# Will this change to a Trainium2 kernel pass its check?

The kernel runs 4 model parts in a row (deberta, fastc, griffin, zamba) on the 8 cores of one Trainium2 chip. It is written with Tile and Bass and kept as a source tree under src/, which a build step joins into one file. The check builds it, runs it in the instruction-level simulator with the race detector on, and compares the outputs with a reference. The source before the change passes.

## The change

~~~diff
--- a/src/common/fold.py
+++ b/src/common/fold.py
@@ -1,6 +1,6 @@
 from src.common.kit import BF, F32
 from src.common.taps import diagonals
-BANKS = (5, 6)
+BANKS = (4, 5)
 def gains(k, name, n, col):
     diag = k.sb(name, [128, n, 128], BF)
     diagonals(k, diag[:], 128, col)
--- a/src/common/softmax.py
+++ b/src/common/softmax.py
@@ -33,7 +33,7 @@
         del jobs[:per_step]
 def scores(k, banks, u):
     ps, q, key = banks.take([128, 1024], F32), u.q(), u.key()
-    warm.on(k, ps[:, :512], 1)
+    warm.on(k, ps[:, :512], 2)
     for lo, hi in ((0, 512), (512, KEYS)):
         k.nc.tensor.matmul(ps[:, lo:hi], lhsT=q, rhs=key[:, lo:hi], start=True, stop=True)
     return ps[:, :KEYS]
--- a/src/fastc/plan.py
+++ b/src/fastc/plan.py
@@ -54,5 +54,5 @@
         Load("f_qkv", [128, KD, c], pieces, "d.end", "f.qkv"), whole("f_wo", [64, 8, D], wo, "d.end", "f.out"),
         whole("f_pw1", [128, KD, 1024], tiles("w_pw1"), "d.end", "f.conv"), whole("f_pw2", [128, KD, D], tiles("w_pw2"), "d.end", "f.conv"),
     ]
-    return ffn(1, "d.out", "f.ffn1") + mid + ffn(2, "d.end", "f.ffn2")
+    return ffn(1, "d.out", "f.ffn1") + mid + ffn(2, "f.qkv", "f.ffn2")
 
--- a/src/griffin/mlp.py
+++ b/src/griffin/mlp.py
@@ -40,7 +40,7 @@
     add_up(k, ps[:], k[f"g_got{half}"])
     k.nc.vector.tensor_tensor(out=y2T[:, here], in0=ps[:], in1=k["g_x1"][:, here], op=ALU.add)
 def rows(k):
-    ps, out = k.ps(6, [128, 4, 128], BF), k.sb("g_rows", [128, 4, 128])
+    ps, out = k.ps(2, [128, 4, 128], BF), k.sb("g_rows", [128, 4, 128])
     for a in range(4):
         k.nc.tensor.transpose(ps[:, a, :], k["y2T"][:, a * 128 : (a + 1) * 128], k["ident"][:])
     k.nc.vector.tensor_copy(out=out[:], in_=ps[:])
--- a/src/schedule.py
+++ b/src/schedule.py
@@ -47,20 +47,20 @@
     d_output.run(k)
     d_mlp.run(k, lambda: f_inputs.build(k))
     z_inputs.patterns(k)
-def build_later_layers(k):
-    g_inputs.build(k)
+def before_griffin(k):
+    k.idle(4)
     z_inputs.build(k)
 def fastc(k):
     y0 = export.rows(k, 0, 96, 768)
     f_qkv.expect(k, y0)
-    f_ffn.first(k, lambda: build_later_layers(k))
+    f_ffn.first(k, lambda: g_inputs.build(k))
     f_qkv.run(k)
     f_attention.run(k)
     export.store(k, 0, y0)
     f_output.run(k)
     f_conv.run(k)
     g_inputs.fold_weights(k)
-    f_ffn.second(k, lambda: k.idle(4))
+    f_ffn.second(k, lambda: before_griffin(k))
     g_inproj.expect(k)
     f_tail.run(k)
 def griffin(k):
@@ -94,6 +94,7 @@
     z_inproj.project(k)
     z_inproj.residual(k)
     z_inproj.convolution(k)
+    z_ssd.prepare(k)
     g_mlp.finish(k, 1)
     k.window.deliver(g_mlp.rows(k)[:])
     k.idle(8)
@@ -102,7 +103,8 @@
     z_ssd.run(k)
     z_output.residual_rows(k)
     z_output.squares(k)
-    z_output.project(k)
+    for t in range(2):
+        z_output.project(k, t)
     z_output.norm_factors(k)
     k.open(*y3)
     for t in range(2):
--- a/src/zamba/output.py
+++ b/src/zamba/output.py
@@ -5,7 +5,8 @@
 from src.zamba.config import D, EPS, HEADS, INNER, TOKENS
 TT, OWN, N = TOKENS // 128, D // 8, 512
 def expect(k, root):
-    k.open(root, got=k.sb("z_got", [128, 8, TT * OWN])[:], ss=k.sb("zo_ss8", [8, TOKENS], F32)[:])
+    k.t["z_gots"] = [k.sb("z_got", [128, 8, OWN]) for _ in range(TT)]
+    k.open(root, **{f"got{t}": got[:] for t, got in enumerate(k["z_gots"])}, ss=k.sb("zo_ss8", [8, TOKENS], F32)[:])
 def residual_rows(k):
     ps, x = k.ps(6, [128, TT, OWN], BF), k.sb("z_xrows", [128, TT, OWN])
     for t in range(TT):
@@ -14,21 +15,19 @@
     k.nc.vector.tensor_copy(out=x[:], in_=ps[:])
 def squares(k):
     k.window.post("ss", rms.own_squares(k, "zo", 6, [m[:] for m in k["z_mgs"]])[:], repeat="R p t -> S (R p) t")
-def project(k):
+def project(k, t):
     nc, mo = k.nc, k["z_mo"]
-    banks, part = Banks(k, [0, 1, 2, 3]), k.sb("z_part", [128, 8, TT, OWN])
+    banks, part = Banks(k, [0, 1, 2, 3]), k.sb("z_part", [128, 8, OWN])
     for c in range(D // N):
-        w = k.stream.get(f"z_wo{c // 2}")
-        for t in range(TT):
-            ps = banks.take([128, N], F32)
-            for h in range(HEADS):
-                nc.tensor.matmul(ps[:], lhsT=mo[:, h, t * 128 : (t + 1) * 128], rhs=w[:, h, c % 2 * N : (c % 2 + 1) * N], start=h == 0, stop=h == HEADS - 1)
-            out, src = part[:, 2 * c : 2 * c + 2, t, :], ps[:].rearrange("p (s f) -> p s f", s=2)
-            if t:
-                nc.scalar.copy(out=out, in_=src)
-            else:
-                nc.vector.tensor_copy(out=out, in_=src)
-    k.window.post("got", part[:].rearrange("p s t f -> p (s t f)"), rearrange="R p (S n) -> S p R n")
+        w, ps = k.stream.get(f"z_wo{c // 2}"), banks.take([128, N], F32)
+        for h in range(HEADS):
+            nc.tensor.matmul(ps[:], lhsT=mo[:, h, t * 128 : (t + 1) * 128], rhs=w[:, h, c % 2 * N : (c % 2 + 1) * N], start=h == 0, stop=h == HEADS - 1)
+        out, src = part[:, 2 * c : 2 * c + 2, :], ps[:].rearrange("p (s f) -> p s f", s=2)
+        if c % 2:
+            nc.scalar.copy(out=out, in_=src)
+        else:
+            nc.vector.tensor_copy(out=out, in_=src)
+    k.window.post(f"got{t}", part[:], rearrange="R p S f -> S p R f")
 def norm_factors(k):
     ps, r = k.ps(7, [128, TT], F32), k.sb("z_rstd", [128, TT], F32)
     for t in range(TT):
@@ -37,7 +36,7 @@
     k.nc.gpsimd.tensor_tensor(out=r[:], in0=r[:], in1=k["neghalf"][:].broadcast_to([128, TT]), op=ALU.pow)
 def finish(k, t):
     ps, out = k.ps(t, [128, OWN], F32), k.sb("y3", [128, OWN])
-    add_up(k, ps[:], k["z_got"][:, :, t * OWN : (t + 1) * OWN])
+    add_up(k, ps[:], k["z_gots"][t])
     k.nc.vector.scalar_tensor_tensor(out=out[:], in0=ps[:], scalar=k["z_rstd"][:, t : t + 1], in1=k["z_xrows"][:, t, :], op0=ALU.mult, op1=ALU.add)
     return out
 
--- a/src/zamba/plan.py
+++ b/src/zamba/plan.py
@@ -8,16 +8,16 @@
 def spans():
     s = Span
     out = [
-        s("z_h", KB * ROW, "g.in", "z.ssd"), s("z_ss8", 2 * ROW, "g.in", "z.proj"), s("z_x", 2 * ROW, "z.proj", "z.out"), s("z_wf", KB * COLS * 2, "g.in", "z.ssd"), s("z_gains", 2 * KB * 256, "f.ffn1", "z.ssd"),
-        s("z_diag", TAPS * TILES * 256, "f.ffn1", "z.conv"), s("z_mask", 384 * 2, "d.end", "z.ssd"), s("z_sel", HEADS * 512, "d.end", "z.ssd"), s("z_one", 4 * TOKENS, "d.end", "z.ssd"),
-        s("z_negA", 4, "f.ffn1", "z.ssd"), s("z_skip", 4 * HEADS, "f.ffn1", "z.ssd"), s("z_skip16", 2 * HEADS, "d.in", "f.ffn1"),
+        s("z_h", KB * ROW, "g.in", "z.ssd"), s("z_ss8", 2 * ROW, "g.in", "z.proj"), s("z_x", 2 * ROW, "z.proj", "z.out"), s("z_wf", KB * COLS * 2, "g.in", "z.ssd"), s("z_gains", 2 * KB * 256, "f.ffn2", "z.ssd"),
+        s("z_diag", TAPS * TILES * 256, "f.ffn2", "z.conv"), s("z_mask", 384 * 2, "d.end", "z.ssd"), s("z_sel", HEADS * 512, "d.end", "z.ssd"), s("z_one", 4 * TOKENS, "d.end", "z.ssd"),
+        s("z_negA", 4, "f.ffn2", "z.ssd"), s("z_skip", 4 * HEADS, "f.ffn2", "z.ssd"), s("z_skip16", 2 * HEADS, "d.in", "f.ffn2"),
         s("z_gz", HEADS * ROW, "z.conv", "z.ssd"), s("z_t", 2 * ROW, "z.conv", copies=3), s("z_u", TILES * (TOKENS + PAD + 1) * 2, "z.proj", "z.conv"),
-        s("z_uc", TILES * ROW, "z.conv", "z.ssd"), s("z_dt", 2 * ROW, "z.proj", "z.ssd", copies=3), s("z_run", 64, "z.ssd"),
+        s("z_uc", TILES * ROW, "z.conv", "z.ssd"), s("z_dt", 2 * ROW, "z.proj", "z.ssd", copies=3), s("z_run", 64, "z.conv", "z.ssd"),
         s("z_G", 384 * 2, "z.ssd"), s("z_fade", 384 * 2, "z.ssd", copies=4), s("z_link", 384 * 2, "z.ssd", copies=2),
         s("z_vd", 2 * HEADS * 256, "z.ssd"), s("z_mg", 2 * ROW, "z.ssd", copies=8), s("z_mo", HEADS * ROW, "z.ssd", "z.out"),
-        s("z_part", FT * ROW, "z.out"), s("z_xrows", 2 * ROW, "z.ssd", "z.end"), s("z_rstd", 8, "z.out", "z.end"), s("y3", ROW, "z.end", copies=2), s("z_got", 16 * ROW, "z.proj", "z.end"), s("zo_ss8", 2 * ROW, "z.proj", "z.end"),
+        s("z_part", FT // 2 * ROW, "z.out", copies=2), s("z_xrows", 2 * ROW, "z.ssd", "z.end"), s("z_rstd", 8, "z.out", "z.end"), s("y3", ROW, "z.end", copies=2), s("z_got", 8 * ROW, "z.proj", "z.end", copies=2), s("zo_ss8", 2 * ROW, "z.proj", "z.end"),
     ]
-    out += Columns.spans("z_cols", 16 + TAPS * TILES + HEADS + 2, "d.in", "f.ffn1", "z.end")
+    out += Columns.spans("z_cols", 16 + TAPS * TILES + HEADS + 2, "d.in", "f.ffn2", "z.end")
     return out + rms.spans("z", TOKENS, "g.end", "z.ssd") + rms.spans("zo", TOKENS, "z.ssd", "z.end")
 def columns(k):
     def v(name):
--- a/src/zamba/ssd.py
+++ b/src/zamba/ssd.py
@@ -4,7 +4,7 @@
 BLOCKS = ((0, 0, 256), (1, 256, 128))
 def token_columns(k):
     dt, run = k["z_dts"]
-    ps, cols = k.ps(6, [128, 2, 2 * HEADS], F32), k.sb("z_run", [128, 2, 2 * HEADS], F32)
+    ps, cols = k.ps(3, [128, 2, 2 * HEADS], F32), k.sb("z_run", [128, 2, 2 * HEADS], F32)
     for b in range(2):
         for i, t in enumerate((run, dt)):
             k.nc.tensor.transpose(ps[:, b, i * HEADS : (i + 1) * HEADS], t[:, b * 128 : (b + 1) * 128], k["ident32"][:HEADS, :HEADS])
@@ -20,23 +20,27 @@
         for h in range(HEADS):
             k.nc.vector.tensor_scalar(out=vd[:, b, h, :], in0=ps[:, h, :], scalar1=cols[:, b, HEADS + h : HEADS + h + 1], scalar2=None, op0=ALU.mult)
     return vd
-def fades(k, cols):
-    nc, banks, out = k.nc, Banks(k, [0, 1]), []
-    run = k["z_dts"][1]
-    for h in range(HEADS):
-        ps, fade = banks.take([128, 384], F32), k.sb("z_fade", [128, 384])
+def prepare(k):
+    nc, run = k.nc, k["z_dts"][1]
+    k.t["z_cols3"], k.t["z_spreads"] = token_columns(k), []
+    for h, bank in enumerate((0, 1, 6, 7)):
+        ps = k.ps(bank, [128, 384], F32)
         for b, lo, n in BLOCKS:
             nc.tensor.matmul(ps[:, lo : lo + n], lhsT=k["z_sel"][:, h, :], rhs=run[:, TOKENS - n :], start=b == 0, stop=False, skip_group_check=True)
         nc.tensor.matmul(ps[:], lhsT=k["ident"][:], rhs=k["z_mask"][:], start=False, stop=True, skip_group_check=True)
+        k["z_spreads"].append(ps)
+def fades(k, cols):
+    out = []
+    for h, ps in enumerate(k["z_spreads"]):
+        fade = k.sb("z_fade", [128, 384])
         for b, lo, n in BLOCKS:
-            nc.scalar.activation(out=fade[:, lo : lo + n], in_=ps[:, lo : lo + n], func=AF.Exp, bias=cols[:, b, h : h + 1], scale=1.0)
+            k.nc.scalar.activation(out=fade[:, lo : lo + n], in_=ps[:, lo : lo + n], func=AF.Exp, bias=cols[:, b, h : h + 1], scale=1.0)
         out.append(fade)
     return out
 def run(k):
-    nc, uc = k.nc, k["z_uc"]
-    cols = token_columns(k)
+    nc, uc, cols = k.nc, k["z_uc"], k["z_cols3"]
     put, get = uc[:, HEADS, :], uc[:, HEADS + 1, :]
-    ps, G = k.ps(7, [128, 384], F32), k.sb("z_G", [128, 384])
+    ps, G = k.ps(2, [128, 384], F32), k.sb("z_G", [128, 384])
     for b, lo, n in BLOCKS:
         nc.tensor.matmul(ps[:, lo : lo + n], lhsT=put[:, b * 128 : (b + 1) * 128], rhs=get[:, TOKENS - n :], start=True, stop=True)
     nc.vector.tensor_copy(out=G[:], in_=ps[:])
~~~

## Review

The diff moves banks, tile lifetimes, the build order in src/schedule.py and splits the zamba output post. In which order do the phases, windows, idle calls and builds stand in src/schedule.py?

~~~text
$ cat -n src/schedule.py | sed -n '1,80p'
1	from contextlib import ExitStack
2	from src.common import consts, export, mlp, warm
3	from src.common.arena import Arena
4	from src.common.kit import AF, ALU, Kit, ds
5	from src.common.stream import Stream
6	from src.deberta import attention as d_attention
7	from src.deberta import inputs as d_inputs
8	from src.deberta import mlp as d_mlp
9	from src.deberta import output as d_output
10	from src.deberta import plan as d_plan
11	from src.deberta import qkv as d_qkv
12	from src.deberta.config import STAGES as D_STAGES
13	from src.fastc import attention as f_attention
14	from src.fastc import conv as f_conv
15	from src.fastc import ffn as f_ffn
16	from src.fastc import inputs as f_inputs
17	from src.fastc import output as f_output
18	from src.fastc import plan as f_plan
19	from src.fastc import qkv as f_qkv
20	from src.fastc import tail as f_tail
21	from src.fastc.config import STAGES as F_STAGES
22	from src.griffin import channels as g_channels
23	from src.griffin import inproj as g_inproj
24	from src.griffin import inputs as g_inputs
25	from src.griffin import mlp as g_mlp
26	from src.griffin import output as g_output
27	from src.griffin import plan as g_plan
28	from src.griffin import recurrent as g_recurrent
29	from src.griffin.config import STAGES as G_STAGES
30	from src.zamba import inproj as z_inproj
31	from src.zamba import inputs as z_inputs
32	from src.zamba import output as z_output
33	from src.zamba import plan as z_plan
34	from src.zamba import ssd as z_ssd
35	from src.zamba.config import STAGES as Z_STAGES
36	STAGES = D_STAGES + F_STAGES + G_STAGES + Z_STAGES
37	def load_inputs(k):
38	    d_inputs.load(k)
39	    f_inputs.load(k)
40	    g_inputs.load(k)
41	    z_inputs.load(k)
42	def deberta(k):
43	    d_inputs.turn_x(k)
44	    d_qkv.first(k)
45	    d_attention.run(k)
46	    f_inputs.patterns(k)
47	    d_output.run(k)
48	    d_mlp.run(k, lambda: f_inputs.build(k))
49	    z_inputs.patterns(k)
50	def build_later_layers(k):
51	    g_inputs.build(k)
52	    z_inputs.build(k)
53	def fastc(k):
54	    y0 = export.rows(k, 0, 96, 768)
55	    f_qkv.expect(k, y0)
56	    f_ffn.first(k, lambda: build_later_layers(k))
57	    f_qkv.run(k)
58	    f_attention.run(k)
59	    export.store(k, 0, y0)
60	    f_output.run(k)
61	    f_conv.run(k)
62	    g_inputs.fold_weights(k)
63	    f_ffn.second(k, lambda: k.idle(4))
64	    g_inproj.expect(k)
65	    f_tail.run(k)
66	def griffin(k):
67	    y1 = export.rows(k, 1, 96, 512)
68	    z_inputs.fold_weights(k)
69	    g_inproj.gather(k)
70	    g_channels.expect(k, y1, **z_inproj.destinations(k))
71	    g_inproj.prepare(k)
72	    k.idle(6)
73	    parts = [g_inproj.project(k, half) for half in range(2)]
74	    k.window.deliver(k["y1"][:])
75	    k.table(AF.Exp)
76	    k.idle(4)
77	    sums = [g_recurrent.gates(k, half, banks) for half, banks in enumerate(((0, 1, 2), (3, 4, 7)))]
78	    for half in range(2):
79	        g_recurrent.scan(k, half, sums[half], *parts[half])
80	    for half in range(2):
~~~

src/schedule.py line 3 gave src/common/arena.py as the likely home of the Span placement. How are spans placed, and what decides whether two tiles share bytes?

~~~text
$ cat -n src/common/arena.py | sed -n '1,64p'
1	import random
2	from concourse import bass
3	SBUF_BYTES = 192 * 1024
4	BANK_BYTES = 2048
5	BANKS = 8
6	ALIGN = 32
7	TRIES = 400
8	class Span:
9	    def __init__(self, name, nbytes, first, last=None, copies=1):
10	        self.name, self.first, self.last, self.copies = name, first, last or first, copies
11	        self.nbytes = -(-nbytes // ALIGN) * ALIGN
12	def lay_out(spans, stages):
13	    at = {s: i for i, s in enumerate(stages)}
14	    named = {}
15	    for s in spans:
16	        one = named.setdefault(s.name, (s.nbytes, s.copies, []))
17	        assert one[:2] == (s.nbytes, s.copies) and at[s.first] <= at[s.last], s.name
18	        one[2].append((at[s.first], at[s.last]))
19	    def size(item):
20	        return item[1][0] * item[1][1]
21	    def life(item):
22	        return sum(b - a + 1 for a, b in item[1][2])
23	    seed = random.Random(1)
24	    for _ in range(TRIES):
25	        by_size, by_life, noise = seed.uniform(0.5, 2.5), seed.uniform(0, 3), seed.uniform(0, 1)
26	        order = sorted(named.items(), key=lambda x: -(size(x) ** by_size) * life(x) ** by_life * seed.uniform(1 - noise / 2, 1 + noise))
27	        plan, peak = place(order)
28	        if peak <= SBUF_BYTES:
29	            return plan
30	    raise AssertionError("no plan fits")
31	def place(items):
32	    placed, plan = [], {}
33	    for name, (nbytes, copies, lives) in items:
34	        size = nbytes * copies
35	        busy = sorted((o, o + n) for o, n, other in placed if any(x <= b and a <= y for a, b in lives for x, y in other))
36	        off = 0
37	        for lo, hi in busy:
38	            if off + size <= lo:
39	                break
40	            off = max(off, hi)
41	        placed.append((off, size, lives))
42	        plan[name] = (off, nbytes, copies)
43	    return plan, max(o + n for o, n, _ in placed)
44	class Arena:
45	    def __init__(self, tc, stack, spans, stages):
46	        self.plan = lay_out(spans, stages)
47	        self.turn = {}
48	        self.sbuf = stack.enter_context(tc.tile_pool(name="arena", bufs=1))
49	        self.psum = stack.enter_context(tc.tile_pool(name="banks", bufs=1, space=bass.MemoryType.PSUM))
50	    def sb(self, name, shape, dtype):
51	        off, nbytes, copies = self.plan[name]
52	        i = self.turn.get(name, 0)
53	        self.turn[name] = i + 1
54	        return self.sbuf.tile(shape, dtype, name=f"{name}_{i}", tag=f"{name}_{i}", offset=off + nbytes * (i % copies))
55	    def ps(self, bank, shape, dtype):
56	        i = self.turn["bank"] = self.turn.get("bank", 0) + 1
57	        return self.psum.tile(shape, dtype, name=f"ps{i}", tag=f"ps{i}", offset=bank * BANK_BYTES)
58	class Banks:
59	    def __init__(self, kit, banks, width=1):
60	        self.kit, self.banks, self.width, self.i = kit, banks, width, 0
61	    def take(self, shape, dtype):
62	        bank = self.banks[self.i % len(self.banks)]
63	        self.i += 1
64	        return self.kit.ps(bank, shape, dtype)
~~~

src/common/arena.py lines 31-43 place spans so that only stage-overlapping lives exclude sharing, line 54 rotates copies, and line 57 puts a new tile on a bank without regard to the old one. What do lines 80-128 of src/schedule.py do in griffin and zamba?

~~~text
$ cat -n src/schedule.py | sed -n '80,128p'
80	    for half in range(2):
81	        g_output.project(k, half)
82	        k.idle(2)
83	    export.store(k, 1, y1)
84	    g_mlp.down(k, 0, g_mlp.hidden(k, 0))
85	def zamba(k):
86	    y2, y3 = export.columns(k, 2, 4, 128), [export.tile(k, 3, t, 256) for t in range(2)]
87	    hid = g_mlp.hidden(k, 1)
88	    g_mlp.finish(k, 0)
89	    z_inproj.gather(k)
90	    g_mlp.down(k, 1, hid)
91	    z_inproj.norm_factor(k)
92	    k.idle(len(k.jobs) - 8)
93	    z_output.expect(k, y2)
94	    z_inproj.project(k)
95	    z_inproj.residual(k)
96	    z_inproj.convolution(k)
97	    g_mlp.finish(k, 1)
98	    k.window.deliver(g_mlp.rows(k)[:])
99	    k.idle(8)
100	    z_inproj.gate(k)
101	    export.store(k, 2, y2)
102	    z_ssd.run(k)
103	    z_output.residual_rows(k)
104	    z_output.squares(k)
105	    z_output.project(k)
106	    z_output.norm_factors(k)
107	    k.open(*y3)
108	    for t in range(2):
109	        k.window.deliver(z_output.finish(k, t)[:], t)
110	    k.window.close()
111	    for t in range(2):
112	        export.store(k, 3, y3[t], 128 * t)
113	def run(tc, ins, outs):
114	    k = Kit(tc, ins, outs)
115	    k.add, k.ds = ALU.add, ds
116	    with ExitStack() as stack:
117	        spans = consts.spans(STAGES[0], STAGES[-1]) + warm.spans(STAGES[0], STAGES[-1]) + mlp.spans("d.mlp", "f.ffn2") + d_plan.spans() + f_plan.spans() + g_plan.spans() + z_plan.spans()
118	        loads = d_plan.loads(k.ins) + f_plan.loads(k.ins) + g_plan.loads(k.ins) + z_plan.loads(k)
119	        k.arena = Arena(tc, stack, spans + [load.span() for load in loads], STAGES)
120	        k.stream = Stream(k, loads)
121	        stack.enter_context(tc.manual_schedule())
122	        consts.build(k)
123	        warm.build(k)
124	        load_inputs(k)
125	        deberta(k)
126	        fastc(k)
127	        griffin(k)
128	        zamba(k)
~~~

The line in src/common/arena.py that decides sharing is line 35, stage by stage, so real call order against declared stages matters. What do ssd.py's token_columns, values, fades and run read and write before the change?

~~~text
$ cat -n src/zamba/ssd.py | sed -n '1,57p'
1	from src.common.arena import Banks
2	from src.common.kit import AF, ALU, BF, F32
3	from src.zamba.config import HEADS, HD, TOKENS
4	BLOCKS = ((0, 0, 256), (1, 256, 128))
5	def token_columns(k):
6	    dt, run = k["z_dts"]
7	    ps, cols = k.ps(6, [128, 2, 2 * HEADS], F32), k.sb("z_run", [128, 2, 2 * HEADS], F32)
8	    for b in range(2):
9	        for i, t in enumerate((run, dt)):
10	            k.nc.tensor.transpose(ps[:, b, i * HEADS : (i + 1) * HEADS], t[:, b * 128 : (b + 1) * 128], k["ident32"][:HEADS, :HEADS])
11	    k.nc.vector.tensor_scalar(out=cols[:, :, :HEADS], in0=ps[:, :, :HEADS], scalar1=-1.0, scalar2=None, op0=ALU.mult)
12	    k.nc.vector.tensor_copy(out=cols[:, :, HEADS:], in_=ps[:, :, HEADS:])
13	    return cols
14	def scaled_values(k, cols):
15	    banks, vd = Banks(k, [4, 5]), k.sb("z_vd", [128, 2, HEADS, HD])
16	    for b in range(2):
17	        ps = banks.take([128, HEADS, HD], BF)
18	        for h in range(HEADS):
19	            k.nc.tensor.transpose(ps[:, h, :], k["z_uc"][:, h, b * 128 : (b + 1) * 128], k["ident"][:])
20	        for h in range(HEADS):
21	            k.nc.vector.tensor_scalar(out=vd[:, b, h, :], in0=ps[:, h, :], scalar1=cols[:, b, HEADS + h : HEADS + h + 1], scalar2=None, op0=ALU.mult)
22	    return vd
23	def fades(k, cols):
24	    nc, banks, out = k.nc, Banks(k, [0, 1]), []
25	    run = k["z_dts"][1]
26	    for h in range(HEADS):
27	        ps, fade = banks.take([128, 384], F32), k.sb("z_fade", [128, 384])
28	        for b, lo, n in BLOCKS:
29	            nc.tensor.matmul(ps[:, lo : lo + n], lhsT=k["z_sel"][:, h, :], rhs=run[:, TOKENS - n :], start=b == 0, stop=False, skip_group_check=True)
30	        nc.tensor.matmul(ps[:], lhsT=k["ident"][:], rhs=k["z_mask"][:], start=False, stop=True, skip_group_check=True)
31	        for b, lo, n in BLOCKS:
32	            nc.scalar.activation(out=fade[:, lo : lo + n], in_=ps[:, lo : lo + n], func=AF.Exp, bias=cols[:, b, h : h + 1], scale=1.0)
33	        out.append(fade)
34	    return out
35	def run(k):
36	    nc, uc = k.nc, k["z_uc"]
37	    cols = token_columns(k)
38	    put, get = uc[:, HEADS, :], uc[:, HEADS + 1, :]
39	    ps, G = k.ps(7, [128, 384], F32), k.sb("z_G", [128, 384])
40	    for b, lo, n in BLOCKS:
41	        nc.tensor.matmul(ps[:, lo : lo + n], lhsT=put[:, b * 128 : (b + 1) * 128], rhs=get[:, TOKENS - n :], start=True, stop=True)
42	    nc.vector.tensor_copy(out=G[:], in_=ps[:])
43	    vd = scaled_values(k, cols)
44	    fade = fades(k, cols)
45	    mixes = Banks(k, [2, 3])
46	    k.t["z_mgs"], mo = [], k.sb("z_mo", [128, HEADS, TOKENS])
47	    for h in range(HEADS):
48	        link = k.sb("z_link", [128, 384])
49	        nc.vector.tensor_tensor(out=link[:], in0=fade[h][:], in1=G[:], op=ALU.mult)
50	        ps = mixes.take([128, TOKENS], F32)
51	        for b, lo, n in BLOCKS:
52	            nc.tensor.matmul(ps[:, TOKENS - n :], lhsT=vd[:, b, h, :], rhs=link[:, lo : lo + n], start=b == 0, stop=b == 1)
53	        t, mg = k.sb("z_mg", [128, TOKENS], F32), k.sb("z_mg", [128, TOKENS], F32)
54	        nc.vector.scalar_tensor_tensor(out=t[:], in0=uc[:, h, :], scalar=k["z_skip"][:, h : h + 1], in1=ps[:], op0=ALU.mult, op1=ALU.add)
55	        nc.vector.tensor_tensor(out=mg[:], in0=t[:], in1=k["z_gz"][:, h, :], op=ALU.mult)
56	        nc.scalar.activation(out=mo[:, h, :], in_=mg[:], func=AF.Copy, scale=k["z_cols_"].at("g_o", h))
57	        k["z_mgs"].append(mg)
~~~

The diff posts got0 and got1 separately, both in the window that z_output.expect opens. How do k.open, k.idle and k.ps work in src/common/kit.py?

~~~text
$ cat -n src/common/kit.py | sed -n '1,35p'
1	from concourse import bass, mybir
2	from src.common.exchange import CORES, Window
3	BF, F32 = mybir.dt.bfloat16, mybir.dt.float32
4	AF, ALU = mybir.ActivationFunctionType, mybir.AluOpType
5	ds = bass.ds
6	class Kit:
7	    def __init__(self, tc, ins, outs):
8	        self.tc, self.nc, self.outs = tc, tc.nc, outs
9	        self.ins = {n: h[tuple(slice(None) for _ in h.shape)] for n, h in ins.items()}
10	        self.t, self.owner = {}, {}
11	        self.ranks, self.jobs = {}, []
12	        self.arena = self.stream = self.window = None
13	    def rank(self, engine):
14	        if engine not in self.ranks:
15	            self.ranks[engine] = getattr(self.nc, engine).partition_id()
16	        return self.ranks[engine]
17	    def sb(self, name, shape, dtype=BF):
18	        tile = self.arena.sb(name, shape, dtype)
19	        self.t[name] = self.owner[tile[:].tensor.name] = tile
20	        return tile
21	    def ps(self, bank, shape, dtype=F32):
22	        return self.arena.ps(bank, shape, dtype)
23	    def table(self, func):
24	        self.nc.scalar.activation(out=self.sb("spare", [128, 1], F32)[:], in_=self["neghalf"][:], func=func)
25	    def later(self, *jobs):
26	        self.jobs += jobs
27	    def idle(self, count):
28	        for _ in range(min(count, len(self.jobs))):
29	            self.jobs.pop(0)()
30	    def open(self, *roots, **dsts):
31	        if self.window:
32	            self.window.close()
33	        self.window = Window(self, dsts, roots)
34	    def __getitem__(self, name):
35	        return self.t[name]
~~~

The split of z_got into two destinations changes the number of posts in a window. How does src/common/exchange.py count posts, semaphores and arrivals?

~~~text
$ cat -n src/common/exchange.py | sed -n '1,36p'
1	from concourse import mybir
2	from concourse.libnrt import PhysicalAddress, get_dma_mask_from_physical, logical_to_physical_core_id
3	CORES = 8
4	GROUPS = [list(range(CORES))]
5	ROOT_ENGINES = 4
6	def route_to_root(arm):
7	    rank = arm.logical % CORES
8	    root = logical_to_physical_core_id(arm.logical - rank, arm.node_id_4, trn_type="TRN2")
9	    free = get_dma_mask_from_physical(arm.pa.phys, root)
10	    usable = [e for e in range(16) if free >> e & 1]
11	    first = rank * ROOT_ENGINES
12	    mask = sum(1 << usable[(first + i) % len(usable)] for i in range(ROOT_ENGINES))
13	    return rank, PhysicalAddress.from_phys(root), mask
14	class Part:
15	    def __init__(self, buf, place, src=None):
16	        self.buf, self.place, self.src = buf, place, src
17	class Window:
18	    def __init__(self, kit, dsts, roots=()):
19	        self.kit, self.dsts, self.roots = kit, dsts, roots
20	        outs = [*dsts.values()] + [root.buf for root in roots]
21	        self.block = kit.tc.collective(replica_groups=GROUPS, shared_outs=outs, sems=len(outs))
22	        self.cc = self.block.__enter__()
23	        self.sems = dict(zip([*dsts, *range(len(roots))], self.cc.sems))
24	    def post(self, name, src, **pattern):
25	        cc, dst, sem = self.cc, self.dsts[name], self.sems[name]
26	        inc = cc.remote_dma_broadcast_einops(dst, src, remote_sem=sem, **pattern)
27	        cc.wait_inc(sem, inc, acquire=[dst])
28	    def deliver(self, src, i=0):
29	        cc, root, sem = self.cc, self.roots[i], self.sems[i]
30	        for arm in self.kit.tc.SwitchCoreId([mybir.EngineType.Pool]):
31	            rank, pa, mask = route_to_root(arm)
32	            cc.remote_dma(root.place(rank), src, remote_sem=sem, pid=pa.pnc, routing_id=pa.rid, dma_engine_mask=mask)
33	            if rank == 0:
34	                cc.wait_inc(sem, CORES * ROOT_ENGINES, acquire=[root.buf])
35	    def close(self):
36	        self.block.__exit__(None, None, None)
~~~

The diff moves z_inputs.build and the stage f.ffn1 to f.ffn2 in the zamba spans. Which loads and spans does src/fastc/plan.py declare?

~~~text
$ cat -n src/fastc/plan.py | sed -n '1,57p'
1	from src.common import norms, softmax, vectors
2	from src.common.arena import Span
3	from src.common.columns import Columns, row, rows_of
4	from src.common.stream import Load
5	from src.fastc.config import D, FF, HD, KD, KF, OWN, TAPS, TOKENS, WIN
6	GAINS = {"gout": "g_out", "bout": "b_out"}
7	ROWS = {"bf1": "b_f1down", "bo": "b_o", "bpw2": "b_pw2", "bf2": "b_f2down"}
8	def spans():
9	    s = Span
10	    out = [
11	        s("f_n", D * 2, "f.ffn1", "f.end", copies=2), s("f_hT", KD * WIN * 2, "f.ffn1", "f.end", copies=2),
12	        s("f_bup1", FF // 4 * 2, "d.in", "f.ffn1"), s("f_bup2", FF // 4 * 2, "d.in", "f.ffn2"), s("f_hid1", KF * OWN * 2, "f.ffn1"), s("f_hid2", KF * OWN * 2, "f.ffn2"),
13	        s("f_x1", D * 4, "f.ffn1", "f.out"),
14	        s("f_hall", KD * TOKENS * 2, "f.ffn1", "f.qkv"), s("f_edge", D * 4, "f.ffn1", "f.out"),
15	        s("f_raw", 6 * 64, "d.in", "d.mlp", copies=2), s("f_cs", 6 * 128 * 2, "d.mlp", copies=2), s("f_C", TOKENS * 2, "d.end", "f.qkv"), s("f_S", TOKENS * 2, "d.end", "f.qkv"),
16	        s("f_sign", 8, "d.out", "d.mlp"), s("f_mask", 40, "d.out", "f.conv"), s("f_side", 8, "d.out", "f.conv"),
17	        s("f_perm", WIN * 2, "d.out", "f.conv"), s("f_diag", TAPS * KD * 256, "d.end", "f.conv"),
18	        s("f_rot", 384 * 4, "f.qkv", copies=4), s("f_qT", TOKENS * 2, "f.qkv", "f.attn"), s("f_kT", TOKENS * 2, "f.qkv", "f.attn"),
19	        s("f_va", 6 * HD * 2, "f.qkv", "f.attn"), s("f_mix", 8 * WIN * 2, "f.attn", "f.out"), s("f_mixr", 8 * WIN * 2, "f.ffn1", "f.out"),
20	        s("f_x2", D * 4, "f.out", "f.ffn2"), s("f_sig", KD * WIN * 4, "f.conv"), s("f_uT", KD * WIN * 2, "f.conv"),
21	        s("f_sT", KD * OWN * 2, "f.conv"), s("f_cv", D * 4, "f.conv"), s("f_x3", D * 4, "f.conv", "f.end"),
22	        s("f_x4", D * 4, "f.end"), s("f_n5", D * 4, "f.end", copies=2), s("y1", D * 2, "f.end", "g.proj"),
23	    ]
24	    out += vectors.spans("f", {n: D for n in GAINS} | {"rows1": len(ROWS) * D}, "d.in", "f.end")
25	    out += Columns.spans("f_cols", 87, "d.in", "d.mlp", "f.end")
26	    return out + softmax.spans("f.attn", "f.attn", 384) + norms.spans("f.ffn1", "f.end")
27	def columns(ins):
28	    def v(name):
29	        return ins["fastc_" + name]
30	    def swap(x):
31	        return x[32:64], x[0:32]
32	    entries = [(n, rows_of(v(n))) for n in ("g_f1", "b_f1", "g_a", "b_a", "g_c", "b_c", "b_pw1", "g_dw", "b_dw", "g_f2", "b_f2")]
33	    entries.append(("taps", [(0, v("taps").rearrange("j (f w) -> (j f) w", w=128))]))
34	    entries += [("bv", row(v("b_v"))), ("bqk", row(v("b_q"), v("b_k"))), ("bsw", row(*swap(v("b_q")), *swap(v("b_k"))))]
35	    return Columns("f_cols", entries)
36	def loads(ins):
37	    every = slice(None)
38	    def tiles(name):
39	        return ins["fastc_" + name].rearrange("(k p) n -> p k n", p=128)
40	    def whole(name, shape, src, when, until):
41	        return Load(name, shape, [((every,) * len(shape), src)], when, until)
42	    def ffn(i, when, until):
43	        up, down = tiles(f"w_f{i}up"), tiles(f"w_f{i}down")
44	        out = [whole(f"f_up{i}{c}", [128, KD, 1024], up[:, :, c * 1024 : (c + 1) * 1024], when, until) for c in range(FF // 1024)]
45	        return out + [whole(f"f_dn{i}{c}", [128, 8, D], down[:, c * 8 : (c + 1) * 8, :], when, until) for c in range(KF // 8)]
46	    wq, wk, wv = tiles("w_q"), tiles("w_k"), tiles("w_v")
47	    parts = [wq, wk, wq[:, :, 32:64], wq[:, :, 0:32], wk[:, :, 32:64], wk[:, :, 0:32], wv]
48	    pieces, c = [], 0
49	    for ap in parts:
50	        pieces.append(((every, every, slice(c, c + ap.shape[2])), ap))
51	        c += ap.shape[2]
52	    wo = ins["fastc_w_o"].rearrange("(h e) n -> e h n", e=HD)
53	    mid = [
54	        Load("f_qkv", [128, KD, c], pieces, "d.end", "f.qkv"), whole("f_wo", [64, 8, D], wo, "d.end", "f.out"),
55	        whole("f_pw1", [128, KD, 1024], tiles("w_pw1"), "d.end", "f.conv"), whole("f_pw2", [128, KD, D], tiles("w_pw2"), "d.end", "f.conv"),
56	    ]
57	    return ffn(1, "d.out", "f.ffn1") + mid + ffn(2, "d.end", "f.ffn2")
~~~

The diff moves g_mlp.rows to bank 2 and z_ssd.prepare ahead of g_mlp.finish half 1. Which banks do hidden, down, finish and rows of src/griffin/mlp.py use, and who reads them?

~~~text
$ cat -n src/griffin/mlp.py | sed -n '1,47p'
1	from src.common import rms
2	from src.common.arena import Banks
3	from src.common.kit import AF, ALU, BF, F32
4	from src.common.matmul import accumulate
5	from src.common.reduce import add_up
6	from src.griffin.config import D, EPS, HALF, HID, KD, MH, TOKENS
7	def hidden(k, half):
8	    nc, w, hall, ss8 = k.nc, k.stream.get("g_gu"), k[f"g_hall{half}"], k[f"g_ss{half}"]
9	    banks = Banks(k, [0, 1, 2, 3])
10	    hid = k.sb("g_hid", [128, MH, HALF])
11	    def product(at):
12	        ps = banks.take([128, HALF], F32)
13	        accumulate(nc, ps[:], [(w[:, f, at : at + 128], hall[:, f, :]) for f in range(KD)])
14	        return ps
15	    rb = None
16	    for m in range(MH):
17	        gate, up = product(m * 128), product(HID + m * 128)
18	        rb = rb or rms.spread(k, "g", 7, ss8, D, EPS)
19	        t, gl, glr = (k.sb(name, [128, HALF], F32) for name in ("g_t", "g_gl", "g_glr"))
20	        nc.vector.tensor_tensor(out=t[:], in0=gate[:], in1=rb[:], op=ALU.mult)
21	        nc.scalar.activation(out=gl[:], in_=t[:], func=AF.Gelu_apprx_tanh)
22	        nc.gpsimd.tensor_tensor(out=glr[:], in0=gl[:], in1=rb[:], op=ALU.mult)
23	        nc.vector.tensor_tensor(out=hid[:, m, :], in0=up[:], in1=glr[:], op=ALU.mult)
24	    return hid
25	def down(k, half, hid):
26	    nc, w = k.nc, k.stream.get("g_down")
27	    banks, part = Banks(k, [4, 5, 6, 7]), k.sb("g_part", [128, KD, HALF])
28	    for f in range(KD):
29	        ps = banks.take([128, HALF], F32)
30	        accumulate(nc, ps[:], [(w[:, m, f * 128 : (f + 1) * 128], hid[:, m, :]) for m in range(MH)])
31	        if f % 2:
32	            nc.scalar.copy(out=part[:, f, :], in_=ps[:])
33	        else:
34	            nc.vector.tensor_copy(out=part[:, f, :], in_=ps[:])
35	    k.window.post(f"got{half}", part[:], rearrange="R p S t -> S p R t")
36	def finish(k, half):
37	    here = slice(half * HALF, (half + 1) * HALF)
38	    y2T = k["y2T"] if half else k.sb("y2T", [128, TOKENS])
39	    ps = k.ps(3, [128, HALF], F32)
40	    add_up(k, ps[:], k[f"g_got{half}"])
41	    k.nc.vector.tensor_tensor(out=y2T[:, here], in0=ps[:], in1=k["g_x1"][:, here], op=ALU.add)
42	def rows(k):
43	    ps, out = k.ps(6, [128, 4, 128], BF), k.sb("g_rows", [128, 4, 128])
44	    for a in range(4):
45	        k.nc.tensor.transpose(ps[:, a, :], k["y2T"][:, a * 128 : (a + 1) * 128], k["ident"][:])
46	    k.nc.vector.tensor_copy(out=out[:], in_=ps[:])
47	    return out
~~~

In src/zamba/plan.py the spans z_run and z_dt both end at z.ssd, and the diff lets z_run begin at z.conv. Which banks and tiles does src/zamba/inproj.py use in project, residual, convolution and gate, around the new prepare?

~~~text
$ cat -n src/zamba/inproj.py | sed -n '1,48p'
1	from src.common import rms
2	from src.common.arena import Banks
3	from src.common.kit import AF, ALU, F32, ds
4	from src.common.matmul import accumulate
5	from src.common.taps import convolve
6	from src.zamba.config import BLOCK, CH, EPS, HEADS, KB, PAD, STATE, TILES, TOKENS
7	def destinations(k):
8	    return {"z_h": k.sb("z_h", [128, KB, TOKENS])[:], "z_ss": k.sb("z_ss8", [8, TOKENS], F32)[:]}
9	def gather(k):
10	    own = k["y2T"][:, :TOKENS]
11	    k.window.post("z_h", own, repeat="R p t -> S p R t")
12	    k.window.post("z_ss", rms.own_squares(k, "z", 7, [own])[:], repeat="R p t -> S (R p) t")
13	def norm_factor(k):
14	    return rms.spread(k, "z", 6, k["z_ss8"], BLOCK, EPS)
15	def residual(k):
16	    k.nc.vector.tensor_copy(out=k.sb("z_x", [128, 2, TOKENS])[:], in_=k["z_h"][:, ds((k.rank("vector") % 4) * 2, 2), :])
17	def product(k, bank, at, n):
18	    ps = bank.take([128, TOKENS], F32)
19	    accumulate(k.nc, ps[:n], [(k["z_wf"][:, f, at : at + n], k["z_h"][:, f, :]) for f in range(KB)])
20	    return ps
21	def project(k):
22	    nc, rb, banks = k.nc, k["z_rb"], Banks(k, [0, 1, 2, 3])
23	    u = k.sb("z_u", [128, TILES, TOKENS + PAD + 1])
24	    nc.vector.memset(u[:, :, :PAD], 0.0)
25	    steps(k, product(k, banks, 2 * CH + 2 * STATE, HEADS), rb)
26	    for i in range(TILES):
27	        nc.vector.tensor_tensor(out=u[:, i, PAD : PAD + TOKENS], in0=product(k, banks, CH + i * 128, 128)[:], in1=rb[:], op=ALU.mult)
28	def gate(k):
29	    nc, gz, banks = k.nc, k.sb("z_gz", [128, HEADS, TOKENS]), Banks(k, [2, 3])
30	    for i in range(HEADS):
31	        t = k.sb("z_t", [128, TOKENS], F32)
32	        nc.vector.tensor_tensor(out=t[:], in0=product(k, banks, i * 128, 128)[:], in1=k["z_rb"][:], op=ALU.mult)
33	        nc.scalar.activation(out=gz[:, i, :], in_=t[:], func=AF.Silu)
34	def steps(k, ps, rb):
35	    nc, cols = k.nc, k["z_cols_"]
36	    dt, da, run = (k.sb("z_dt", [HEADS, TOKENS], F32) for _ in range(3))
37	    nc.vector.tensor_tensor(out=da[:], in0=ps[:HEADS], in1=rb[:HEADS], op=ALU.mult)
38	    nc.scalar.activation(out=dt[:], in_=da[:], func=AF.Softplus, bias=cols.at("dt_bias"), scale=1.0)
39	    nc.vector.tensor_scalar(out=da[:], in0=dt[:], scalar1=k["z_negA"][:], scalar2=None, op0=ALU.mult)
40	    nc.vector.tensor_tensor_scan(out=run[:], data0=k["z_one"][:], data1=da[:], initial=0.0, op0=ALU.mult, op1=ALU.add)
41	    k.t["z_dts"] = (dt, run)
42	def convolution(k):
43	    nc, u, uc = k.nc, k["z_u"], k.sb("z_uc", [128, TILES, TOKENS])
44	    banks = Banks(k, [4, 5])
45	    for i in range(TILES):
46	        ps = banks.take([128, TOKENS], F32)
47	        convolve(k, ps[:], k["z_diag"][:, i], u[:, i], TOKENS)
48	        nc.scalar.activation(out=uc[:, i, :], in_=ps[:], func=AF.Silu)
~~~

The diff moves z_inputs.build into f_ffn.second, after k.idle(4); g_inputs.build stays in f_ffn.first. Where does src/fastc/ffn.py hand on the callback, and which banks does it use there?

~~~text
$ cat -n src/fastc/ffn.py | sed -n '1,21p'
1	from src.common import norms
2	from src.common.arena import Banks
3	from src.common.kit import AF, ALU, F32
4	from src.common.mlp import CHUNK, Block, feed_forward
5	from src.fastc.config import D, EPS, KD, KF, OWN
6	def block(k, i, x, row, out, between):
7	    nc, cols = k.nc, k["f_cols_"]
8	    n, hT, hid = k.sb("f_n", [OWN, D]), k.sb("f_hT", [128, KD, OWN]), k.sb(f"f_hid{i}", [128, KF, OWN])
9	    mean, rstd = norms.layer_stats(k, x, EPS)
10	    norms.normalize(k, n[:], x, mean, rstd)
11	    norms.turn(k, Banks(k, [4, 5]), n[:], KD, norms.affine_evac(k, hT, lambda f: cols.at(f"g_f{i}", f), lambda f: cols.at(f"b_f{i}", f)))
12	    ps = k.ps(0, [128, D], F32)
13	    def up(kt, c):
14	        return k.stream.get(f"f_up{i}{c // 2}")[:, kt, c % 2 * CHUNK : (c % 2 + 1) * CHUNK]
15	    body = Block(up, lambda m: k.stream.get(f"f_dn{i}{m // 8}")[:, m % 8, :], KD, KF, D, AF.Silu, k[f"f_bups{i}"], (row,))
16	    feed_forward(k, body, ps[:OWN], hT, hid, Banks(k, [1, 2, 3]), Banks(k, [6, 7]), between)
17	    nc.vector.scalar_tensor_tensor(out=out, in0=ps[:OWN], scalar=0.5, in1=x, op0=ALU.mult, op1=ALU.add)
18	def first(k, between):
19	    block(k, 1, k["y0"][:, :D], k["f_bf1"], k.sb("f_x1", [128, D], F32)[:OWN], between)
20	def second(k, between):
21	    block(k, 2, k["f_x3"][:], k["f_bf2"], k.sb("f_x4", [OWN, D], F32)[:], between)
~~~

The fold banks 4 and 5 may meet tiles that stay live across an idle call: src/schedule.py line 76 folds between griffin's project and gates. Do results in banks 4 or 5 outlive prepare or project in src/griffin/inproj.py?

~~~text
$ cat -n src/griffin/inproj.py | sed -n '1,50p'
1	from src.common import norms
2	from src.common.arena import Banks
3	from src.common.kit import AF, ALU, F32
4	from src.common.matmul import accumulate
5	from src.common.taps import convolve
6	from src.griffin import channels
7	from src.griffin.config import BLOCK, EPS, EXT, HALF, KB, MAIN, OWN, PAD, TOKENS
8	def expect(k):
9	    k.open(h=k.sb("g_h", [128, KB, 768])[:], x=k.sb("g_x", [128, 768])[:])
10	def gather(k):
11	    nc, y1 = k.nc, k["y1"]
12	    sq, ss = k.sb("f_n5", [OWN, BLOCK], F32), k.sb("ln_mv", [128, 2], F32)
13	    nc.scalar.activation(out=sq[:], in_=y1[:], func=AF.Square, accum_out=ss[:OWN, 0:1])
14	    rstd = norms.rstd_of(k, ss[:OWN, 0:1], OWN, EPS, 1.0 / BLOCK)
15	    yn = k.sb("g_yn", [OWN, BLOCK])
16	    nc.vector.tensor_scalar(out=yn[:], in0=y1[:], scalar1=rstd, scalar2=None, op0=ALU.mult)
17	    ynT, y1T = k.sb("g_ynT", [128, KB, OWN]), k.sb("g_y1T", [128, 2, KB, OWN])
18	    banks = Banks(k, [4, 5])
19	    norms.turn(k, banks, yn[:], KB, lambda f, ps: nc.vector.tensor_copy(out=ynT[:, f, :], in_=ps))
20	    k.window.post("h", ynT[:], repeat="R p k t -> S p k (R t)")
21	    norms.turn(k, banks, y1[:], KB, lambda f, ps: nc.vector.tensor_copy(out=y1T[:, 0, f, :], in_=ps))
22	    nc.vector.tensor_copy(out=y1T[:, 1], in_=y1T[:, 0])
23	    k.window.post("x", y1T[:].rearrange("p c f t -> p (c f) t"), rearrange="R p S t -> S p (R t)")
24	def prepare(k):
25	    k.t["g_us"] = [k.sb("g_u", [128, TOKENS + PAD]) for _ in range(2)]
26	    for t in k["g_us"]:
27	        k.nc.vector.memset(t[:, :PAD], 0.0)
28	def project(k, half):
29	    nc, cols, wf, h, u = k.nc, k["g_cols_"], k["g_wf"], k["g_h"], k["g_us"]
30	    banks, first = Banks(k, [0, 1, 2, 3]), half * HALF
31	    def product(at, n):
32	        ps = banks.take([128, HALF], F32)
33	        accumulate(nc, ps[:n], [(wf[:, f, at : at + n], h[:, f, first : first + HALF]) for f in range(KB)])
34	        return ps
35	    here = slice(PAD + first, PAD + first + HALF)
36	    side, uc = ([k.sb(name, [128, HALF]) for _ in range(2)] for name in ("g_side", "g_uc"))
37	    pu = product(MAIN, MAIN)
38	    nc.vector.tensor_scalar(out=u[0][:, here], in0=pu[:], scalar1=cols.at("b_u"), scalar2=None, op0=ALU.add)
39	    pe = product(2 * MAIN, 2 * EXT)
40	    nc.scalar.add(out=u[1][:EXT, here], in_=pe[EXT : 2 * EXT], add=cols.at("yu_e", part=slice(EXT, 2 * EXT)))
41	    py = product(0, MAIN)
42	    conv = Banks(k, [4, 5])
43	    for i, (diag, n, post) in enumerate((("g_diag", MAIN, channels.post_main), ("g_diag_e", EXT, channels.post_extra))):
44	        ps = conv.take([128, HALF], F32)
45	        convolve(k, ps[:n], k[diag][:], u[i][:n, first : first + HALF + PAD], HALF)
46	        nc.vector.tensor_copy(out=uc[i][:n], in_=ps[:n])
47	        post(k, "u", half, uc[i])
48	    nc.scalar.activation(out=side[0][:], in_=py[:], func=AF.Gelu_apprx_tanh, bias=cols.at("b_y"), scale=1.0)
49	    nc.scalar.activation(out=side[1][:EXT], in_=pe[:EXT], func=AF.Gelu_apprx_tanh, bias=cols.at("yu_e", part=slice(0, EXT)), scale=1.0)
50	    return uc, side
~~~

The lines of src/griffin/inproj.py close that one: conv tiles in banks 4 and 5 are copied at line 46 and project returns SBUF tiles. src/schedule.py line 77 gives gates bank 4. Does src/griffin/recurrent.py finish reading that bank before the folds of line 82?

~~~text
$ cat -n src/griffin/recurrent.py | sed -n '1,49p'
1	from src.common.kit import AF, ALU, F32
2	from src.common.matmul import accumulate
3	from src.griffin import channels
4	from src.griffin.config import EXT, HALF, KR, MAIN
5	TINY = 1e-30
6	def gates(k, half, banks):
7	    w, every, out = k.stream.get("g_ri"), k[f"g_u{half}"], []
8	    for (at, n), bank in zip(((0, MAIN), (2 * MAIN, 2 * EXT), (MAIN, MAIN)), banks):
9	        ps = k.ps(bank, [128, HALF], F32)
10	        accumulate(k.nc, ps[:n], [(w[:, c, at : at + n], every[:, c, :]) for c in range(KR)])
11	        out.append(ps)
12	    return out
13	def decay(k, sums):
14	    act, hb, hc = k.nc.scalar.activation, k["g_hb"], k["g_hc"]
15	    thr, thi, keep = ([k.sb("g_" + n, [128, HALF], F32) for _ in range(2)] for n in ("thr", "thi", "keep"))
16	    r, extra, i = sums
17	    e, f = slice(0, EXT), slice(EXT, 2 * EXT)
18	    act(out=thr[0][:], in_=r[:], func=AF.Tanh, bias=hb[:, 0:1], scale=0.5)
19	    act(out=keep[0][:], in_=thr[0][:], func=AF.Exp, bias=hc[:, 0:1], scale=hc[:, 0:1])
20	    act(out=thr[1][e], in_=extra[e], func=AF.Tanh, bias=hb[e, 2:3], scale=0.5)
21	    act(out=keep[1][e], in_=thr[1][e], func=AF.Exp, bias=hc[e, 1:2], scale=hc[e, 1:2])
22	    act(out=thi[1][e], in_=extra[f], func=AF.Tanh, bias=hb[f, 2:3], scale=0.5)
23	    act(out=thi[0][:], in_=i[:], func=AF.Tanh, bias=hb[:, 1:2], scale=0.5)
24	    return keep, thi
25	def scan(k, half, sums, ucs, sides):
26	    nc, dve, pool = k.nc, k.nc.vector, k.nc.gpsimd
27	    part = (MAIN, EXT)
28	    keep, thi = decay(k, sums)
29	    q, iu, trail = ([k.sb("g_" + x, [128, HALF], F32) for _ in part] for x in ("q", "iu", "trail"))
30	    dve.scalar_tensor_tensor(out=q[0][:], in0=keep[0][:], scalar=-0.25, in1=keep[0][:], op0=ALU.mult, op1=ALU.mult)
31	    dve.tensor_scalar(out=q[0][:], in0=q[0][:], scalar1=0.25, scalar2=TINY, op0=ALU.add, op1=ALU.max)
32	    e = slice(0, EXT)
33	    pool.tensor_tensor(out=q[1][e], in0=keep[1][e], in1=keep[1][e], op=ALU.mult)
34	    pool.tensor_scalar(out=q[1][e], in0=q[1][e], scalar1=-0.25, scalar2=0.25, op0=ALU.mult, op1=ALU.add)
35	    pool.tensor_scalar(out=q[1][e], in0=q[1][e], scalar1=1.0, scalar2=TINY, op0=ALU.min, op1=ALU.max)
36	    for i, n in enumerate(part):
37	        nc.scalar.activation(out=q[i][:n], in_=q[i][:n], func=AF.Sqrt)
38	    dve.scalar_tensor_tensor(out=iu[0][:], in0=thi[0][:], scalar=1.0, in1=ucs[0][:], op0=ALU.add, op1=ALU.mult)
39	    pool.tensor_scalar(out=iu[1][e], in0=thi[1][e], scalar1=1.0, scalar2=1.0, op0=ALU.add, op1=ALU.mult)
40	    pool.tensor_tensor(out=iu[1][e], in0=iu[1][e], in1=ucs[1][e], op=ALU.mult)
41	    dve.tensor_tensor(out=iu[0][:], in0=iu[0][:], in1=q[0][:], op=ALU.mult)
42	    pool.tensor_tensor(out=iu[1][e], in0=iu[1][e], in1=q[1][e], op=ALU.mult)
43	    for i, (n, post) in enumerate(zip(part, (channels.post_main, channels.post_extra))):
44	        start = k["g_trails"][i][:n, HALF - 1 :] if half else 0.0
45	        dve.tensor_tensor_scan(out=trail[i][:n], data0=keep[i][:n], data1=iu[i][:n], initial=start, op0=ALU.mult, op1=ALU.add)
46	        ts = k.sb("g_ts", [128, HALF])
47	        dve.tensor_tensor(out=ts[:n], in0=trail[i][:n], in1=sides[i][:n], op=ALU.mult)
48	        post(k, "t", half, ts)
49	    k.t["g_trails"] = trail
~~~

src/griffin/recurrent.py lines 18-23 read each gate bank inside scan, ahead of the folds at src/schedule.py line 82, so bank 4 is closed there. The computed placement of src/common/arena.py lines 24-30 was not worked out and stays open. Does the changed kernel pass the check?

## Verdict

1. Altered: fold banks, two matmul warm-ups, ffn 2 load stage, z_inputs.build position, early prepare, split z_got post.
2. Folds on banks 4 and 5: before, 5 and 6. In f_ffn.second, norms.turn has used 4, ps holds 0, feed_forward uses 1, 2, 3, 6 and 7. Closed.
3. Spreads hold 0, 1, 6, 7 from prepare until fades. Between stand finish (3), rows (2), folds (4, 5), gate (2, 3), G (2), values (4, 5). rows left bank 6 for this. Closed. token_columns reads z_dts, set in project; z_run now starts at z.conv.
4. Split post: each destination has its own tile, semaphore and acquire; src/common/exchange.py zips them; closing the window precedes finish. Closed.
5. Weighing most, open: the new placement might fail to fit, or put f_n5 (stage f.end, taken in gather) on z_wf, taken just before. Lives mostly shrink, so likely it fits and passes.

Forecast: passes.

## The check

~~~text
tile_stack_deberta_fastc_griffin_zamba.py: 50 modules, 1727 lines
Relative error of output 0 in the simulator: 3.490e-03
Relative error of output 1 in the simulator: 4.742e-03
Relative error of output 2 in the simulator: 7.241e-03
Relative error of output 3 in the simulator: 8.332e-03
1 passed
~~~

## What the pass rests on

The changed kernel passed with errors up to 8.332e-03 on the four outputs. The spreads on banks 0, 1, 6 and 7 stay live past g_mlp.rows, which left bank 6 for bank 2. What do the library and docs say of a tile requested at an offset whose earlier tile still has readers to come?

~~~text
$ grep -rnE 'waiting for tile slot|offset=.*(overlap|release)|overlap.*(offset|slot)|released.*(last|overlap)|implicit.*release|manual_schedule' docs
(library or docs, not printed)
~~~

The listing pointed to docs/trainium-docs/programming-models/02-tile.md lines 48 and 184: overlapping offsets are allowed and Tile adds waits for the tiles written earlier. What does the whole of line 48 state about readers of the earlier tile that come after the later tile's first write?

~~~text
$ grep -rnE 'Tiles with offsets may overlap|waits until the tiles written|every wait that the data needs' docs/trainium-docs/programming-models/02-tile.md
(library or docs, not printed)
~~~

The line of 02-tile.md on offsets was cut in the first listing of docs. What follows it at lines 46 to 50 on how a tile at an overlapping offset waits, and for which accesses?

~~~text
$ cat -n docs/trainium-docs/programming-models/02-tile.md | sed -n '46,50p'
(library or docs, not printed)
~~~

02-tile.md line 48 answers it: the first write on shared bytes waits for the last use of the tile written earlier there. With rows back on bank 6, that tile is the third spread of prepare, last read in fades. Does PE, held at the transposes of rows, then keep fades from ever coming?

src/griffin/mlp.py line 43 puts the rows transposes on bank 2 because z_ssd.prepare already wrote the spread of h equal to 2 to bank 6 and fades reads it with ScalarE much later. On bank 6 the first transpose has to wait for that last read. PE issues in written order, so the gate products and the G matmuls stand behind it; ScalarE has the gate Silu calls, which need those products, ahead of the fades Exp. The waits close a circle, and the build should refuse it.

~~~diff
--- a/src/griffin/mlp.py
+++ b/src/griffin/mlp.py
@@ -40,7 +40,7 @@
     add_up(k, ps[:], k[f"g_got{half}"])
     k.nc.vector.tensor_tensor(out=y2T[:, here], in0=ps[:], in1=k["g_x1"][:, here], op=ALU.add)
 def rows(k):
-    ps, out = k.ps(2, [128, 4, 128], BF), k.sb("g_rows", [128, 4, 128])
+    ps, out = k.ps(6, [128, 4, 128], BF), k.sb("g_rows", [128, 4, 128])
     for a in range(4):
         k.nc.tensor.transpose(ps[:, a, :], k["y2T"][:, a * 128 : (a + 1) * 128], k["ident"][:])
     k.nc.vector.tensor_copy(out=out[:], in_=ps[:])
~~~

Likely a deadlock at the build: Tile's scheduler should stop with a message on a tile slot, the PE transpose of rows waiting for bank 6 while the fades activation on ScalarE never comes; no core should run.

~~~text
tile_stack_deberta_fastc_griffin_zamba.py: 50 modules, 1727 lines
E   concourse.bass_interp.DeadlockException: Deadlock detected!
E   Tile ps242_4199 (needed by I-4201, InstMatmult from src/griffin/mlp.py:45) is waiting for a slot of tag 'ps242' (without tag= or offset=, a tile's tag is its name) of pool 'banks' (bufs=1); live tiles on the bytes of that tag's free slots: ps239_4181.
E   If tiles on the same bytes must be live at the same time, give one of them other bytes, for example with offset= or a larger ring window.
Core 0 deadlocked waiting for tile slot ps242_4199 (space=PSUM, bytes=262144, tag=Some("ps242_banks_100")) in I-4201
(cores stuck: [0]; every core's waits and its program are in check.log)
1 failed
~~~

## Why

In the changed kernel, z_ssd.prepare writes four spreads to PSUM banks 0, 1, 6 and 7, and fades in src/zamba/ssd.py reads them after g_mlp.rows, the last folds and the gate products, which all stay off those banks. With rows put back on bank 6, Tile's scheduler refused the build: ps242, needed by the matmul instruction from src/griffin/mlp.py line 45, waited for bytes of the live tile ps239. The gate products are written behind rows on PE, and the Silu calls that need them ahead of the fades Exp on ScalarE. The runs isolate the bank of rows alone; the fold banks, load stage, moved build, split post and SBUF placement were not tried singly. In these runs, rows failed on a bank whose earlier tile was still to be read by later-written code, and held on a bank whose earlier readers were written before it.

Read before the verdict: src/schedule.py:1-80, src/common/arena.py:1-64, src/schedule.py:80-128, src/zamba/ssd.py:1-57, src/common/kit.py:1-35, src/common/exchange.py:1-36, src/fastc/plan.py:1-57, src/griffin/mlp.py:1-47, src/zamba/inproj.py:1-48, src/fastc/ffn.py:1-21, src/griffin/inproj.py:1-50, src/griffin/recurrent.py:1-49.
